# Will this change to a Trainium2 kernel pass its check?

The kernel runs 3 model parts in a row (fnetb, mingru, cerebras) on the 8 cores of one Trainium2 chip. It is written with Tile and Bass and kept as a source tree under src/, which a build step joins into one file. The check builds it, runs it in the instruction-level simulator with the race detector on, and compares the outputs with a reference. The source before the change passes.

## The change

~~~diff
--- a/src/plan.py
+++ b/src/plan.py
@@ -28,8 +28,8 @@
     rows.insert(rows.index(down[3]), lambda: core.stream.keep(DEEP))
     deep, shallow = (lambda: core.stream.keep(DEEP)), (lambda: core.stream.keep(DEPTH))
     rows += [*gates[1:3], shallow, *gates[3:], *keys(2, 4), *y, *o, *keys(4, 7), deep, *gated[:2], *early(0, 2), *keys(7, 10), *gated[2:], shallow]
-    rows += [*gated_down, *early(2, 4), deep, *early(4, 8), *keys(10, 14), shallow, *keys(14, 16), *heads[:2], ("block sent",), *heads[2:3], ("rows sent",)]
-    rows += [*heads[3:6], *later(8, 12), *heads[6:], *later(12, 16), *dense[:4]]
+    rows += [*gated_down, *early(2, 4), deep, *early(4, 8), *keys(10, 14), shallow, *keys(14, 16), *later(8, 10), ("block sent",), *heads[:2], ("rows sent",)]
+    rows += [*heads[2:6], *later(10, 12), *heads[6:], *later(12, 16), *dense[:4]]
     rows += [("mixed",), lambda: core.stream.cut_at(SHORT), *dense[4:7], ("summed",), *dense[7:9], lambda: core.stream.cut_at(RUN), *dense[9:]]
     core.stream.list(rows)
 
--- a/src/schedule.py
+++ b/src/schedule.py
@@ -126,29 +126,29 @@
     wait(c.ACT, *c.rows_sent)
     ready = turn_over(c, 2, summed, mingru.EPS, False, mem["xt0"], mingru.MLP_GAIN, keep=mem["keep"], idle=16, function=F.Silu)
     counts = gated.up(c, mem["xt0"], ready)
+    preload(c, F.Sqrt)
     c.stream.pump()
     sums.send(c, 3, blocks.product(c, 0, counts), s=0)
     c.marks["block sent"] = c.sum_sent
     c.stream.pump()
-    second = blocks.product(c, 1, counts)
-    c.keys.flip("adadada")
-    return second
-def hand_over(c, second):
+    c.keys.flip("adadadada")
+    return counts
+def hand_over(c, counts):
     summed = sums.receive(c, 3)
     rows = c.mem["rows"]
     a, d = sums.copy(c, 0, rows, [n for _, n in summed])
+    c.second = blocks.product(c, 1, counts)
     wait(c.POOL, *c.links.cast.now)
     wait(c.POOL, c.act, a)
     wait(c.POOL, c.dve, d)
     of = lambda t, r: t[64 * (r % 2) : 64 * (r % 2) + 64]
     c.marks["rows sent"] = c.pool, c.links.fan_out(c.links.rows, c.mem["row_in"][:], lambda r: of(rows[:], r))
     c.stream.pump()
-    counted = norm.stats(c, [rows[:, 0:384], rows[:, 384:768]], cerebras.EPS, True, [(c.act, a), (c.dve, d)])
-    wait(c.POOL, *counted[0])
+    counted = norm.stats(c, [rows[:, 0:384], rows[:, 384:768]], cerebras.EPS, True, [(c.act, a), (c.dve, d)], quick=True)
+    wait(c.POOL, *counted[1])
     stat = c.mem["stat"][:, 0:4]
     v = c.links.fan_out(c.links.stats, c.mem["stat_in"][:, 0:4], lambda r: of(stat, r), (c.links.rows, c.links.stats))
     x_slice, row_in = c.mem["x_slice"], c.mem["row_in"]
-    c.second_sent = c.dve, sums.send(c, 4, second)[1]
     c.sliced = c.links.swap(c.links.slices, lambda h: x_slice[64 * h : 64 * h + 64, :], lambda r: row_in[:, 192 * (r % 4) : 192 * (r % 4) + 192])
     c.holds(c.pool, *c.names("rows", "row_in", "x_slice", "stat", "stat_in"))
     c.holds(c.dve, rows)
@@ -156,10 +156,11 @@
 def attention(c, arrived):
     mem = c.mem
     c.stream.pump()
-    c.keys.flip("aaaaaaaddad")
+    c.keys.flip("adadadada")
     assert c.keys.n == BANKS
     c.stream.pump()
     normalized = intake.normalize(c, arrived)
+    c.second_sent = c.dve, sums.send(c, 4, c.second)[1]
     warm(c, 24)
     ready = intake.flip(c, normalized)
     warm(c, 6)
~~~

## Review

The diff moves send 4, the second product and key flips, adds a preload, makes the statistics quick and reorders the stream plan. The question here is what surrounds the changed functions in src/schedule.py.

~~~text
$ cat -n src/schedule.py | sed -n '115,194p'
115	    counts = trail.trail(c, carry.combine(c, received), prepared)
116	    c.stream.pump()
117	    product = lambda s: out.product(c, s, "go", 6, lambda f: (c.dve, counts[s, f]), "out_bias")
118	    sums.send(c, 2, product(1))
119	    preload(c, F.Sqrt)
120	    product(0)
121	def gated_part(c):
122	    mem = c.mem
123	    c.keys.flip("adada")
124	    summed = sums.receive(c, 2)
125	    c.stream.pump()
126	    wait(c.ACT, *c.rows_sent)
127	    ready = turn_over(c, 2, summed, mingru.EPS, False, mem["xt0"], mingru.MLP_GAIN, keep=mem["keep"], idle=16, function=F.Silu)
128	    counts = gated.up(c, mem["xt0"], ready)
129	    c.stream.pump()
130	    sums.send(c, 3, blocks.product(c, 0, counts), s=0)
131	    c.marks["block sent"] = c.sum_sent
132	    c.stream.pump()
133	    second = blocks.product(c, 1, counts)
134	    c.keys.flip("adadada")
135	    return second
136	def hand_over(c, second):
137	    summed = sums.receive(c, 3)
138	    rows = c.mem["rows"]
139	    a, d = sums.copy(c, 0, rows, [n for _, n in summed])
140	    wait(c.POOL, *c.links.cast.now)
141	    wait(c.POOL, c.act, a)
142	    wait(c.POOL, c.dve, d)
143	    of = lambda t, r: t[64 * (r % 2) : 64 * (r % 2) + 64]
144	    c.marks["rows sent"] = c.pool, c.links.fan_out(c.links.rows, c.mem["row_in"][:], lambda r: of(rows[:], r))
145	    c.stream.pump()
146	    counted = norm.stats(c, [rows[:, 0:384], rows[:, 384:768]], cerebras.EPS, True, [(c.act, a), (c.dve, d)])
147	    wait(c.POOL, *counted[0])
148	    stat = c.mem["stat"][:, 0:4]
149	    v = c.links.fan_out(c.links.stats, c.mem["stat_in"][:, 0:4], lambda r: of(stat, r), (c.links.rows, c.links.stats))
150	    x_slice, row_in = c.mem["x_slice"], c.mem["row_in"]
151	    c.second_sent = c.dve, sums.send(c, 4, second)[1]
152	    c.sliced = c.links.swap(c.links.slices, lambda h: x_slice[64 * h : 64 * h + 64, :], lambda r: row_in[:, 192 * (r % 4) : 192 * (r % 4) + 192])
153	    c.holds(c.pool, *c.names("rows", "row_in", "x_slice", "stat", "stat_in"))
154	    c.holds(c.dve, rows)
155	    return v
156	def attention(c, arrived):
157	    mem = c.mem
158	    c.stream.pump()
159	    c.keys.flip("aaaaaaaddad")
160	    assert c.keys.n == BANKS
161	    c.stream.pump()
162	    normalized = intake.normalize(c, arrived)
163	    warm(c, 24)
164	    ready = intake.flip(c, normalized)
165	    warm(c, 6)
166	    q, k = heads.query_and_key(c, ready)
167	    preload(c, F.Exp)
168	    multiplied = scores.multiply(c, q, k)
169	    blocks.second(c)
170	    scored = scores.cached(c, c.keys, q)
171	    new = scores.new(c, multiplied)
172	    c.stream.pump()
173	    d, a, spread = weights.rows(c, scored, new)
174	    v = heads.value(c)
175	    ready = weights.columns(c, d, a)
176	    mix.new(c, spread, v)
177	    mixed = mix.cached(c, ready)
178	    preload(c, F.Sqrt)
179	    mix.exchange(c, mixed)
180	    c.stream.pump()
181	def dense_part(c):
182	    output.exchange(c, output.project(c))
183	    c.stream.pump()
184	    c.holds(c.pool, *c.parts[0])
185	    wait(c.POOL, *c.dve.now)
186	    send_rows(c, 1, lambda r: c.mem["keep" if r % 2 else "rows"][:])
187	    warm(c, 90)
188	    ready = widen.flip(c, widen.normalize(c))
189	    preload(c, F.Gelu_apprx_tanh)
190	    warm(c, 12)
191	    dense.exchange(c, dense.shares(c, ready))
192	    c.holds(c.pool, *c.parts[1])
193	    warm(c, 30)
194	    last.finish(c, dense.total(c), c.third)
~~~

Schedule.py lines 146 and 147 wait for counted[0], which the change replaces with quick=True and counted[1]. The question here is what norm.stats returns with and without quick, and which engines write the stat tile.

~~~text
$ cat -n src/common/norm.py | sed -n '1,76p'
1	from concourse import mybir
2	from src.common.consts import EPS
3	from src.common.rsqrt import rsqrt
4	from src.common.tick import wait
5	A = mybir.AluOpType
6	IDENTITY, SQRT = mybir.ActivationFunctionType.Identity, mybir.ActivationFunctionType.Sqrt
7	def halves(core):
8	    return [core.bank[h][:, 0:384] for h in (0, 1)]
9	def stats(core, pieces, eps, centred, ready=(), keep=None, of="", quick=False):
10	    c, raw = core, core.mem["raw" + of]
11	    for i in (0, 1):
12	        if ready:
13	            wait(c.DVE, *ready[i])
14	        if keep is not None:
15	            if i:
16	                wait(c.DVE, c.act, a)
17	            wait(c.ACT, *((c.dve, v) if i else ready[1]))
18	            a = c.act.by(c.ACT.copy(keep[:, 384 * (1 - i) : 384 * (1 - i) + 384], pieces[1 - i]))
19	        v = c.dve.by(c.DVE.bn_stats(raw[:, 6 * i : 6 * i + 6], pieces[i]))
20	    if keep is not None:
21	        c.holds(c.act, keep)
22	        c.kept = a
23	    wait(c.DVE, c.dve, v)
24	    c.holds(c.dve, raw)
25	    return aggregate(c, raw[:], eps, centred, of, quick)
26	def aggregate(core, raw, eps, centred, of="", quick=False):
27	    c, st = core, core.mem["stat" + of]
28	    v = c.dve.by(c.DVE.bn_aggr(st[:, 0:2], raw))
29	    wait(c.DVE, c.dve, v)
30	    if not centred:
31	        v = c.dve.by(c.DVE.scalar_tensor_tensor(st[:, 1:2], st[:, 0:1], st[:, 0:1], st[:, 1:2], op0=A.mult, op1=A.add))
32	        wait(c.DVE, c.dve, v)
33	    if quick:
34	        return quick_root(c, v, eps, centred, of)
35	    v = rsqrt(c, st[:, 1:2], eps, st)
36	    if centred:
37	        wait(c.DVE, c.dve, v)
38	        v = c.dve.by(c.DVE.tensor_scalar(st[:, 3:4], st[:, 0:1], st[:, 2:3], -1.0, op0=A.mult, op1=A.mult))
39	    c.holds(c.dve, st)
40	    return (c.dve, v), (c.dve, v)
41	def quick_root(core, v, eps, centred, of=""):
42	    c, st, i = core, core.mem["stat" + of], EPS.index(eps)
43	    wait(c.ACT, c.dve, v)
44	    a = c.act.by(c.ACT.activation(st[:, 4:5], st[:, 1:2], SQRT, bias=c.mem["eps"][:, i : i + 1], scale=1.0))
45	    wait(c.DVE, c.act, a)
46	    v = n = c.dve.by(c.DVE.reciprocal(st[:, 2:3], st[:, 4:5]))
47	    if centred:
48	        wait(c.DVE, c.dve, v)
49	        n = c.dve.by(c.DVE.tensor_scalar(st[:, 3:4], st[:, 0:1], st[:, 2:3], -1.0, op0=A.mult, op1=A.mult))
50	    c.holds(c.dve, st)
51	    c.holds(c.act, st, c.mem["eps"])
52	    return (c.dve, v), (c.dve, n)
53	def on_dve(core, out, piece, centred, of=""):
54	    c, st = core, core.mem["stat" + of]
55	    if centred:
56	        return c.dve.by(c.DVE.tensor_scalar(out, piece, st[:, 0:1], st[:, 2:3], op0=A.subtract, op1=A.mult))
57	    return c.dve.by(c.DVE.tensor_scalar(out, piece, st[:, 2:3], None, op0=A.mult))
58	def on_act(core, out, piece, centred, of=""):
59	    c, st = core, core.mem["stat" + of]
60	    return c.act.by(c.ACT.activation(out, piece, IDENTITY, bias=st[:, 3:4] if centred else 0.0, scale=st[:, 2:3]))
61	def diagonal(core, ready):
62	    c, st, diag = core, core.mem["stat"], core.mem["diag"]
63	    wait(c.DVE, *ready[0])
64	    v = c.dve.by(c.DVE.tensor_scalar(diag[:], c.mem["ident"][:], st[:, 2:3], None, op0=A.mult))
65	    c.holds(c.dve, st, diag, c.mem["ident"])
66	    return v
67	def scale(core, pieces, centred, ready, of=""):
68	    c, st, rows, n = core, core.mem["stat" + of], core.mem["rows" + of], pieces[0].shape[1]
69	    wait(c.ACT, *ready[1])
70	    wait(c.DVE, *ready[0])
71	    wait(c.DVE, c.act, c.kept)
72	    a = on_act(c, rows[:, n:768], pieces[1], centred, of)
73	    d = on_dve(c, rows[:, 0:n], pieces[0], centred, of)
74	    c.holds(c.dve, st, rows)
75	    c.holds(c.act, st, rows)
76	    return d, a
~~~

Schedule.py line 151 sends sum 4 in hand_over, and the change moves this send behind intake.normalize. The question here is what sums.send, receive and copy read, write and count in src/common/sums.py.

~~~text
$ cat -n src/common/sums.py | sed -n '1,45p'
1	from src.common.tick import wait
2	def product(core, s, terms):
3	    c, counts = core, []
4	    for h in (0, 1):
5	        for i, (lhsT, rhs, ready) in enumerate(terms):
6	            if ready:
7	                wait(c.PE, *ready)
8	            ins = c.PE.matmul(c.bank[2 * s + h][:, 0:384], lhsT=lhsT, rhs=rhs(h), start=i == 0, stop=i == len(terms) - 1)
9	        counts.append(c.pe.by(ins))
10	    c.holds(c.pe, c.bank[2 * s], c.bank[2 * s + 1])
11	    return counts
12	def copy(core, s, out, counts):
13	    c = core
14	    wait(c.ACT, c.pe, counts[0])
15	    a = c.act.by(c.ACT.copy(out[:, 0:384], c.bank[2 * s][:, 0:384]))
16	    wait(c.DVE, c.pe, counts[1])
17	    d = c.dve.by(c.DVE.tensor_copy(out[:, 384:768], c.bank[2 * s + 1][:, 0:384]))
18	    c.holds(c.act, out, c.bank[2 * s])
19	    c.holds(c.dve, out, c.bank[2 * s + 1])
20	    return a, d
21	def send(core, e, counts, s=1):
22	    c, out, into = core, core.mem["send"], core.mem[f"recv{e}"]
23	    for eng in (c.ACT, c.DVE):
24	        wait(eng, *c.links.sent.now)
25	    a, d = copy(c, s, out, counts)
26	    wait(c.POOL, c.act, a)
27	    wait(c.POOL, c.dve, d)
28	    c.sum_sent = c.pool, c.links.to_pair(c.links.pair[e], c.links.sent, into[:], out[:])
29	    c.holds(c.pool, into, out)
30	    return a, d
31	def receive(core, e):
32	    c, counts, came = core, [], core.mem[f"recv{e}"]
33	    wait(c.PE, *c.links.pair[e].now)
34	    for h in (0, 1):
35	        ins = c.PE.matmul(c.bank[h][:, 0:384], lhsT=c.mem["ident"][:], rhs=came[:, 384 * h : 384 * h + 384], start=False, stop=True, skip_group_check=True)
36	        counts.append((c.pe, c.pe.by(ins)))
37	    c.holds(c.pe, came, c.mem["ident"], c.bank[0], c.bank[1])
38	    return counts
39	def share(core, e, xt, ready):
40	    c = core
41	    for tick, n in ready:
42	        wait(c.POOL, tick, n)
43	    c.links.to_pair(c.links.shared[e], c.links.lent, xt[:, 1], xt[:, 0])
44	    c.holds(c.pool, xt)
45	    return [ready, [c.links.shared[e].now]]
~~~

Schedule.py lines 130, 133 and 169 call product and second of blocks. The question here is which PSUM banks the second product takes, and which semaphores it waits on, in src/mingru/blocks.py.

~~~text
$ cat -n src/mingru/blocks.py | sed -n '1,28p'
1	from concourse import bass, mybir
2	from src.common import sums
3	from src.common.tick import wait
4	ADD = mybir.AluOpType.add
5	def mark_own(core):
6	    c, own, ident = core, core.mem["own"], core.mem["ident"]
7	    v = c.dve.by(c.DVE.memset(own[:], 0.0))
8	    wait(c.DVE, c.dve, v)
9	    c.dve.by(c.DVE.tensor_copy(own[:].rearrange("p b t -> p (b t)")[:, bass.ds(c.slots[0][0], 128)], ident[:]))
10	    c.holds(c.dve, own, ident)
11	def product(core, b, counts):
12	    c, mem = core, core.mem
13	    w, terms = c.stream.use(*(f"md{k}" for k in range(4))), []
14	    for f in range(8):
15	        rhs = lambda h, f=f: w[f // 2][:, f % 2, 384 * h : 384 * h + 384]
16	        terms.append((mem["hidden"][:, f, 128 * b : 128 * b + 128], rhs, (c.dve, counts[f // 2, 1])))
17	    terms.append((mem["own"][:, b, :], lambda h: mem["keep"][:, 384 * h : 384 * h + 384], c.owned))
18	    done = sums.product(c, b, terms)
19	    c.holds(c.pe, *c.names("hidden", "own", "keep"))
20	    if b:
21	        c.stream.free(*(f"md{k}" for k in range(4)))
22	    return done
23	def second(core):
24	    c, mem = core, core.mem
25	    wait(c.DVE, *c.links.pair[4].now)
26	    wait(c.DVE, *c.second_sent)
27	    c.dve.by(c.DVE.tensor_tensor(mem["keep"][:], mem["send"][:], mem["recv4"][:], op=ADD))
28	    c.holds(c.dve, *c.names("keep", "send", "recv4"))
~~~

Schedule.py lines 134, 159 and 160 flip keys by letters and then assert c.keys.n against BANKS. The question here is what a letter does and what BANKS equals, in src/cerebras/keys.py.

~~~text
$ cat -n src/cerebras/keys.py | sed -n '1,27p'
1	from src.common import ring
2	from src.common.tick import wait
3	BANKS = 48
4	class Keys:
5	    def __init__(self, core):
6	        self.core, self.n = core, 0
7	    def flip(self, engines):
8	        c = self.core
9	        out = c.mem["flipped_keys"][:]
10	        for letter in engines:
11	            i, part = divmod(self.n, 3)
12	            w, at = c.stream.use(f"key{i}"), 4 + self.n % 4
13	            bank = ring.take(c, at)
14	            for s in range(4):
15	                to = bank[:].rearrange("p (f s n) -> p s f n", f=4, s=4)[:, s]
16	                ins = c.PE.matmul(to, lhsT=w[:, part, 128 * s : 128 * s + 128], rhs=c.mem["ident"][:].rearrange("p (f n) -> p f n", f=4), start=True, stop=True)
17	            v = c.pe.by(ins)
18	            c.holds(c.pe, bank, c.mem["ident"], c.stream.by_name[f"key{i}"].tensor)
19	            if part == 2:
20	                c.stream.free(f"key{i}")
21	            eng, tick = (c.ACT, c.act) if letter == "a" else (c.DVE, c.dve)
22	            wait(eng, c.pe, v)
23	            piece = out[:, 4 * self.n : 4 * self.n + 4, :].rearrange("p f s -> p (f s)")
24	            tick.by(eng.copy(piece, bank[:]) if letter == "a" else eng.tensor_copy(piece, bank[:]))
25	            ring.done(c, at, tick)
26	            c.holds(tick, c.mem["flipped_keys"])
27	            self.n += 1
~~~

The move puts send 4 between intake.normalize and intake.flip, and banks 2 and 3 stay live until its copies. The question here is which engines normalize and flip use, and which banks and waits they take, in src/cerebras/intake.py.

~~~text
$ cat -n src/cerebras/intake.py | sed -n '1,31p'
1	from src.common import norm
2	from src.common.flip import gained
3	from src.common.tick import wait
4	from src.cerebras.config import BIAS, GAIN
5	def normalize(core, arrived):
6	    c, x = core, core.mem["row_in"]
7	    for eng in (c.DVE, c.ACT):
8	        wait(eng, c.pool, arrived)
9	    counts = norm.scale(c, [x[:, 0:512], x[:, 512:768]], True, [(c.pool, arrived)] * 2, of="_in")
10	    c.holds(c.dve, x)
11	    c.holds(c.act, x)
12	    return counts
13	def flip(core, counts):
14	    c, mem, ready = core, core.mem, {}
15	    wait(c.PE, c.dve, counts[0])
16	    wait(c.PE, c.act, counts[1])
17	    flipped = []
18	    for h in (0, 1):
19	        for i in range(3):
20	            at = 128 * (3 * h + i)
21	            ins = c.PE.matmul(c.bank[h][:, 64 * i : 64 * i + 64], lhsT=mem["rows_in"][:, at : at + 128], rhs=mem["ident"][0:64, 0:64], start=True, stop=True)
22	        flipped.append(c.pe.by(ins))
23	    for h, eng, tick in ((0, c.DVE, c.dve), (1, c.ACT, c.act)):
24	        wait(eng, c.pe, flipped[h])
25	        for i in range(3):
26	            for j in (3 * h + i, 6 + 3 * h + i):
27	                ins = gained(c, h, mem["h_t"][:, j, :], c.bank[h][:, 64 * i : 64 * i + 64], c.columns.col(GAIN, j), c.columns.col(BIAS, j))
28	                ready[j] = (tick, tick.by(ins))
29	        c.holds(tick, mem["h_t"], c.bank[h], mem["cols"])
30	    c.holds(c.pe, *c.names("rows_in", "ident"), c.bank[0], c.bank[1])
31	    return {j: ready[j] for i in range(3) for j in (i, 6 + i, 3 + i, 9 + i)}
~~~

blocks.py lines 25 to 27 show that second writes the sum of send and recv4 into keep after waits on pair 4 and on second_sent, a DVE count, whereas sums.py line 15 lets ACT write half of send. The ACT half of the send 4 copy has no direct wait in blocks.second, line 26. The question here is whether query_and_key in src/cerebras/heads.py makes DVE wait on a later ACT count, and which banks it takes.

~~~text
$ cat -n src/cerebras/heads.py | sed -n '1,49p'
1	from concourse import mybir
2	from src.common import ring
3	from src.common.ready import nudge
4	from src.common.tick import wait
5	from src.cerebras.config import K_BIAS, Q_BIAS
6	A = mybir.AluOpType
7	IDENTITY = mybir.ActivationFunctionType.Identity
8	def of_head(ap, i):
9	    return ap.rearrange("p (b h) -> p h b", h=3)[:, i]
10	def query_and_key(core, ready):
11	    c, mem, counts, order = core, core.mem, {}, list(ready)
12	    for bank, n in ((2, "q"), (3, "k")):
13	        w = c.stream.use(*(f"c{n}{k}" for k in range(3)))
14	        for i in range(3):
15	            for k in order:
16	                wait(c.PE, *ready[k])
17	                lhsT, first, last = w[k // 4][:, k % 4, 128 * i : 128 * i + 128], k == order[0], k == order[-1]
18	                ins = c.PE.matmul(c.bank[bank][:, 64 * i : 64 * i + 64], lhsT=lhsT, rhs=mem["h_t"][:, k, :], start=first, stop=last)
19	                if bank + i == 2 and not last:
20	                    nudge(c)
21	        counts[n] = c.pe.by(ins)
22	        c.stream.free(*(f"c{n}{k}" for k in range(3)))
23	    wait(c.ACT, c.pe, counts["q"])
24	    wait(c.DVE, c.pe, counts["k"])
25	    for i in range(3):
26	        at = slice(64 * i, 64 * i + 64)
27	        a = c.ACT.activation(of_head(mem["q_t"][:], i), c.bank[2][:, at], IDENTITY, bias=c.columns.col(Q_BIAS, i), scale=1.0)
28	        d = c.DVE.tensor_scalar(of_head(mem["k_t"][:], i), c.bank[3][:, at], c.columns.col(K_BIAS, i), None, op0=A.add)
29	    c.act.by(a)
30	    c.dve.by(d)
31	    c.holds(c.pe, mem["h_t"], c.bank[2], c.bank[3])
32	    c.holds(c.act, mem["q_t"], mem["cols"], c.bank[2])
33	    c.holds(c.dve, mem["k_t"], mem["cols"], c.bank[3])
34	    return c.act.n, c.dve.n
35	def value(core):
36	    c, mem, out = core, core.mem, ring.take(core, 4)[0:64, 0:384]
37	    w = c.stream.use(*(f"cv{k}" for k in range(3)))
38	    wait(c.PE, *c.last.now)
39	    c.PE.matmul(out, lhsT=mem["ones"][:, 0:64], rhs=mem["v_bias"][:], start=True, stop=False)
40	    for k in range(12):
41	        ins = c.PE.matmul(out, lhsT=mem["h_t"][:, k, :], rhs=w[k // 4][:, k % 4, :], start=False, stop=k == 11)
42	    v = c.pe.by(ins)
43	    c.stream.free(*(f"cv{k}" for k in range(3)))
44	    wait(c.ACT, c.pe, v)
45	    c.act.by(c.ACT.copy(mem["new_v"][:], out))
46	    ring.done(c, 4, c.act)
47	    c.holds(c.pe, *c.names("h_t", "ones", "v_bias"), c.bank[4])
48	    c.holds(c.act, mem["new_v"])
49	    return c.act.n
~~~

Schedule.py lines 168 and 169 run scores.multiply just before blocks.second. The question here is whether multiply in src/cerebras/scores.py makes DVE wait on an ACT count that follows the ACT copy into send.

~~~text
$ cat -n src/cerebras/scores.py | sed -n '1,33p'
1	from concourse import mybir
2	from src.common.tick import wait, waits
3	from src.cerebras.keys import BANKS
4	A = mybir.AluOpType
5	def cached(core, keys, q):
6	    c, mem = core, core.mem
7	    assert keys.n == BANKS
8	    wait(c.PE, c.act, q)
9	    for i in range(4, 8):
10	        waits(c.PE, c.evacuated[i])
11	    for f in range(192):
12	        ins = c.PE.matmul(c.bank[1][:, f : f + 1], lhsT=mem["flipped_keys"][:, f, :], rhs=mem["q_t"][:, f : f + 1], start=True, stop=True)
13	    wait(c.DVE, c.pe, c.pe.by(ins))
14	    c.holds(c.pe, *c.names("flipped_keys", "q_t"), c.bank[1])
15	    v = c.dve.by(c.DVE.tensor_copy(mem["scores"][:], c.bank[1][:, 0:192]))
16	    c.holds(c.dve, mem["scores"], c.bank[1])
17	    return v
18	def multiply(core, q, k):
19	    c, mem = core, core.mem
20	    wait(c.DVE, c.act, q)
21	    wait(c.DVE, c.dve, k)
22	    v = c.dve.by(c.DVE.tensor_tensor(mem["qk"][:], mem["q_t"][:], mem["k_t"][:], op=A.mult))
23	    c.holds(c.dve, *c.names("q_t", "k_t", "qk"))
24	    return v
25	def new(core, multiplied):
26	    c, mem = core, core.mem
27	    wait(c.PE, c.dve, multiplied)
28	    for i in range(3):
29	        lhsT = mem["qk"][:].rearrange("p (b h) -> p h b", h=3)[:, i]
30	        ins = c.PE.matmul(c.bank[2][0:64, i : i + 1], lhsT=lhsT, rhs=mem["ones32"][:], start=True, stop=True)
31	    v = c.pe.by(ins)
32	    c.holds(c.pe, *c.names("qk", "ones32"), c.bank[2])
33	    return v
~~~

In intake.py line 31 tile 0 comes first and is a DVE count, so PE may write bank 2 before the ACT copy in send. The question here is whether gained in flip.py adds an ACT wait.

~~~text
$ cat -n src/common/flip.py | sed -n '1,30p'
1	from concourse import mybir
2	from src.common.tick import wait, waits
3	A = mybir.AluOpType
4	IDENTITY = mybir.ActivationFunctionType.Identity
5	def gained(core, act, out, piece, gain, bias):
6	    if act:
7	        return core.ACT.activation(out, piece, IDENTITY, bias=bias if bias is not None else 0.0, scale=gain)
8	    if bias is None:
9	        return core.DVE.tensor_scalar(out, piece, gain, None, op0=A.mult)
10	    return core.DVE.tensor_scalar(out, piece, gain, bias, op0=A.mult, op1=A.add)
11	def flip(core, xt, ready, rows, by, gain, bias=None):
12	    c, split, flipped = core, 3 if bias else 4, []
13	    waits(c.PE, ready)
14	    for h, chunks in ((0, range(split)), (1, range(split, 6))):
15	        for i, j in enumerate(chunks):
16	            ins = c.PE.matmul(c.bank[h][:, 128 * i : 128 * i + 128], lhsT=rows[:, 128 * j : 128 * j + 128], rhs=by[:], start=True, stop=True)
17	        flipped.append(c.pe.by(ins))
18	    c.holds(c.pe, rows, by)
19	    for h, eng, tick in ((0, c.DVE, c.dve), (1, c.ACT, c.act)):
20	        wait(eng, c.pe, flipped[h])
21	        wait(eng, *c.links.lent.now)
22	        if not (h or bias):
23	            piece, gains = c.bank[0][:].rearrange("p (j t) -> p j t", j=4), c.columns.span(gain, 0, 4)
24	            ins = c.DVE.tensor_tensor(xt[:, 0, 0:4, :], piece, gains.unsqueeze(2).broadcast_to([128, 4, 128]), op=A.mult)
25	        else:
26	            for i, j in enumerate(range(split, 6) if h else range(split)):
27	                ins = gained(c, h, xt[:, 0, j, :], c.bank[h][:, 128 * i : 128 * i + 128], c.columns.col(gain, j), c.columns.col(bias, j) if bias else None)
28	        tick.by(ins)
29	        c.holds(tick, xt, c.bank[h], c.mem["cols"])
30	    return [c.dve.now, c.act.now]
~~~

Schedule.py lines 163 and 165 warm PE between normalize and query_and_key. The question here is which bank warm and nudge write and whether either makes PE wait on ACT, in src/common/ready.py.

~~~text
$ cat -n src/common/ready.py | sed -n '1,15p'
1	from src.common import ring
2	def warm(core, n):
3	    ident, out = core.mem["ident"][:], ring.take(core, 4 + core.keys.n % 4)[:].rearrange("p (f n) -> p f n", f=4)
4	    for _ in range(n // 4):
5	        core.PE.matmul(out, lhsT=ident, rhs=ident.unsqueeze(1).broadcast_to([128, 4, 128]), start=True, stop=True)
6	def nudge(core):
7	    ident = core.mem["ident"][:]
8	    core.PE.matmul(ring.take(core, 7)[:, 0:128], lhsT=ident, rhs=ident, start=True, stop=True)
9	def spare(core):
10	    core.dve.by(core.DVE.memset(core.mem["spare"][:], 0.0))
11	    core.holds(core.dve, core.mem["spare"])
12	def preload(core, function):
13	    c, spare = core, core.mem["spare"]
14	    c.act.by(c.ACT.activation(spare[:, 1:2], spare[:, 0:1], function))
15	    c.holds(c.act, spare)
~~~

The waits read so far go through wait and waits with an engine, a tick and a count. The question here is whether src/common/tick.py adds or skips any wait beyond the one named.

~~~text
$ cat -n src/common/tick.py | sed -n '1,21p'
1	class Tick:
2	    def __init__(self, tc, name, fresh=False):
3	        self.sem = tc.alloc_semaphore(name, fresh=fresh)
4	        self.name, self.n, self.base, self.seen = name, 0, 0, {}
5	    def by(self, ins, k=1):
6	        ins.then_inc(self.sem, k)
7	        self.n += k
8	        return self.n
9	    def arrives(self, k):
10	        self.n += k
11	        return self.n
12	    @property
13	    def now(self):
14	        return self, self.n
15	def wait(eng, tick, value):
16	    if value > max(tick.base, tick.seen.get(id(eng), 0)):
17	        eng.wait_ge(tick.sem, value - tick.base)
18	        tick.seen[id(eng)] = value
19	def waits(eng, pairs):
20	    for tick, value in pairs:
21	        wait(eng, tick, value)
~~~

Keys.py lines 13 and 25 take and release banks 4 to 7 by ring.take and ring.done. The question here is what waits ring.take places on PE, since those could order PE behind ACT work.

~~~text
$ cat -n src/common/ring.py | sed -n '1,7p'
1	from src.common.tick import waits
2	def take(core, i):
3	    waits(core.PE, core.evacuated[i])
4	    return core.bank[i]
5	def done(core, i, tick):
6	    core.evacuated[i] = [tick.now]
7	    core.holds(tick, core.bank[i])
~~~

Tick.py, ring.py and ready.py add no later ACT wait: banks 4 and 7 were evacuated before send 4, and gained has no wait. So PE may overwrite bank 2, read by ACT, unordered.

## Verdict

1. The change delays product(1), moves send 4 behind intake.normalize, reorders Pool and the stream, makes the statistics quick and flips two of the 48 key pieces earlier.
2. Keys: 7+11 and 9+9 both give 18. Closed.
3. Statistics: counted[1] follows the last DVE write of stat (norm.py line 49). Likely closed; cerebras.EPS itself was not read.
4. send read by DVE in second: scores.py line 20 waits for an ACT count after the copy. Closed.
5. Bank 2 weighs most. sums.py line 15 has ACT read bank 2. Before, this preceded ACT's normalize, whose count PE awaits at intake.py line 16. Now it follows that count. intake.py line 31 orders tiles 0, 6, 3, and tiles 0 and 6 are DVE counts. heads.py lines 16 to 18 therefore let PE write bank 2 for tiles 0 and 6 before it waits for ACT at tile 3. warm and nudge await evacuations of banks 4 and 7 from before the send. Nothing orders the read and the write: data race.

Forecast: data race.

## The check

~~~text
tile_stack_fnetb_mingru_cerebras.py: 52 modules, 1790 lines
E   concourse.bass_interp.WorkerRaceCondition: Worker process crashed during simulation: 1 (exit code 1), 2 (exit code 1), 3 (exit code 1), 4 (exit code 1), 5 (exit code 1), 7 (exit code 1), 8 (exit code 1)
E   Worker 1 raised bass_rust.PsumBankConflict: PSUM bank conflict (core 0): PE WRITE(bank2) and the earlier Activation READ(bank2) both use PSUM bank 2, partitions 0-31, and nothing orders them: the earlier instruction is Activation instruction #142 and engine PE is only synchronized with Activation instructions through #141. Two engines may not access one 2048-byte PSUM bank within the same 32-partition quadrant at the same time, reads included and whether or not their bytes overlap (here partitions 0-127 on Activation and 0-127 on PE): the bank is one single-ported RAM per partition and the hardware does not arbitrate. On trn2 the NEFF runs to completion and NRT reports TRAINIUM_NC_ERROR_TYPE_PSUM_COLLISION (NRT_EXEC_COMPLETED_WITH_ERR, code 1004), a colliding read can return corrupted data and a colliding Activation or DVE write is mostly dropped; measured for every pairing of a PE write, an Activation read or write and a DVE read or write in one block, clean across quadrants and across banks. Order the two with a semaphore wait, or put them on different banks. (neuron-cc's sched
E   Prior Instruction I-6610 : ACT TensorCopy wait:S[sent]>=64 out=[dt.bfloat16@timed_kernel/send_105_set:[[768, 128], [1, 384]]] in=[dt.float32@bank2_set:[[512, 128], [1, 384]]]  update:S[act]++1 layer=timed_kernel
E   Current Instruction I-6910 :  PE Matmult wait:S[dve]>=139 out=[dt.float32@bank2_set:[[512, 128], [1, 64]]] in=[dt.bfloat16@timed_kernel/h_t_160_set:[[768, 128], [1, 64]], dt.bfloat16@timed_kernel/cq0_4885_set:[[1536, 128], [1, 128]]] start_tensor_calc=True stop_tensor_calc=False tile_size=(128, 128) tile_position=(0, 0)  layer=timed_kernel
E   Prior READ AP: PhysicalAccessPattern(ap=[[512, 128], [1, 384]], offset=0, dtype=dt.float32, dynamic_ap_info=None, memref='bank2', memsetref='bank2_set', shape_register=None, bass_ap=None)
E   Current WRITE AP: PhysicalAccessPattern(ap=[[512, 128], [1, 64]], offset=0, dtype=dt.float32, dynamic_ap_info=None, memref='bank2', memsetref='bank2_set', shape_register=None, bass_ap=None)
E   Prior Instruction Traceback:
E     File "test_sim_stack_fnetb_mingru_cerebras.py", line 1161, in test_tile_stack_fnetb_mingru_cerebras
E       _rtest()
E     File "test_sim_stack_fnetb_mingru_cerebras.py", line 867, in test_tile_stack_fnetb_mingru_cerebras
E       _ret = tile_stack_fnetb_mingru_cerebras_kernel(tc, ins, outs)
E     File "src/main.py:17, in tile_stack_fnetb_mingru_cerebras_kernel
E       schedule__run(tc, ins, outs)
E     File "src/schedule.py:25, in schedule__run
E       schedule__attention(c, schedule__hand_over(c, schedule__gated_part(c)))
E     File "src/schedule.py:163, in schedule__attention
E       c.second_sent = c.dve, common_sums__send(c, 4, c.second)[1]
E     File "src/common/sums.py:25, in common_sums__send
E       a, d = common_sums__copy(c, s, out, counts)
E     File "src/common/sums.py:15, in common_sums__copy
E       a = c.act.by(c.ACT.copy(out[:, 0:384], c.bank[2 * s][:, 0:384]))
E   Current Instruction Traceback:
E     File "test_sim_stack_fnetb_mingru_cerebras.py", line 1161, in test_tile_stack_fnetb_mingru_cerebras
E       _rtest()
E     File "test_sim_stack_fnetb_mingru_cerebras.py", line 867, in test_tile_stack_fnetb_mingru_cerebras
E       _ret = tile_stack_fnetb_mingru_cerebras_kernel(tc, ins, outs)
E     File "src/main.py:17, in tile_stack_fnetb_mingru_cerebras_kernel
E       schedule__run(tc, ins, outs)
E     File "src/schedule.py:25, in schedule__run
E       schedule__attention(c, schedule__hand_over(c, schedule__gated_part(c)))
E     File "src/schedule.py:167, in schedule__attention
E       q, k = cerebras_heads__query_and_key(c, ready)
E     File "src/cerebras/heads.py:18, in cerebras_heads__query_and_key
E       ins = c.PE.matmul(c.bank[bank][:, 64 * i : 64 * i + 64], lhsT=lhsT, rhs=mem["h_t"][:, k, :], start=first, stop=last)
E   (The other workers' errors are in this exception's `raised`, and on stderr.)
1 failed
~~~

## Finding the cause

The verdict run confirmed the data race: a PsumBankConflict on bank 2 between the ACT copy of send 4 and the first PE matmul of query_and_key. The question here is whether check.log names any other conflict for the remaining workers.

~~~text
$ grep -rnE 'Worker [0-9]+ raised|(RaceCondition|SemaphoreRace|BankConflict).*:' check.log
407:E   concourse.bass_interp.WorkerRaceCondition: Worker process crashed during simulation: 1 (exit code 1), 2 (exit code 1), 3 (exit code 1), 4 (exit code 1), 5 (exit code 1), 7 (exit code 1), 8 (exit code 1)
408:E   Worker 1 raised bass_rust.PsumBankConflict: PSUM bank conflict (core 0): PE WRITE(bank2) and the earlier Activation READ(bank2) both use PSUM bank 2, partitions 0-31, and nothing orders them: the earlier instruction is Activation instruction #142 and engine PE is only synchronized with Activation instructions t
~~~

The traceback of the run places the send at src/schedule.py line 163 and query_and_key at line 167. The question here is the exact text of the changed lines of attention, where a PE wait on the ACT count of the copy could stand.

~~~text
$ cat -n src/schedule.py | sed -n '121,172p'
121	def gated_part(c):
122	    mem = c.mem
123	    c.keys.flip("adada")
124	    summed = sums.receive(c, 2)
125	    c.stream.pump()
126	    wait(c.ACT, *c.rows_sent)
127	    ready = turn_over(c, 2, summed, mingru.EPS, False, mem["xt0"], mingru.MLP_GAIN, keep=mem["keep"], idle=16, function=F.Silu)
128	    counts = gated.up(c, mem["xt0"], ready)
129	    preload(c, F.Sqrt)
130	    c.stream.pump()
131	    sums.send(c, 3, blocks.product(c, 0, counts), s=0)
132	    c.marks["block sent"] = c.sum_sent
133	    c.stream.pump()
134	    c.keys.flip("adadadada")
135	    return counts
136	def hand_over(c, counts):
137	    summed = sums.receive(c, 3)
138	    rows = c.mem["rows"]
139	    a, d = sums.copy(c, 0, rows, [n for _, n in summed])
140	    c.second = blocks.product(c, 1, counts)
141	    wait(c.POOL, *c.links.cast.now)
142	    wait(c.POOL, c.act, a)
143	    wait(c.POOL, c.dve, d)
144	    of = lambda t, r: t[64 * (r % 2) : 64 * (r % 2) + 64]
145	    c.marks["rows sent"] = c.pool, c.links.fan_out(c.links.rows, c.mem["row_in"][:], lambda r: of(rows[:], r))
146	    c.stream.pump()
147	    counted = norm.stats(c, [rows[:, 0:384], rows[:, 384:768]], cerebras.EPS, True, [(c.act, a), (c.dve, d)], quick=True)
148	    wait(c.POOL, *counted[1])
149	    stat = c.mem["stat"][:, 0:4]
150	    v = c.links.fan_out(c.links.stats, c.mem["stat_in"][:, 0:4], lambda r: of(stat, r), (c.links.rows, c.links.stats))
151	    x_slice, row_in = c.mem["x_slice"], c.mem["row_in"]
152	    c.sliced = c.links.swap(c.links.slices, lambda h: x_slice[64 * h : 64 * h + 64, :], lambda r: row_in[:, 192 * (r % 4) : 192 * (r % 4) + 192])
153	    c.holds(c.pool, *c.names("rows", "row_in", "x_slice", "stat", "stat_in"))
154	    c.holds(c.dve, rows)
155	    return v
156	def attention(c, arrived):
157	    mem = c.mem
158	    c.stream.pump()
159	    c.keys.flip("adadadada")
160	    assert c.keys.n == BANKS
161	    c.stream.pump()
162	    normalized = intake.normalize(c, arrived)
163	    c.second_sent = c.dve, sums.send(c, 4, c.second)[1]
164	    warm(c, 24)
165	    ready = intake.flip(c, normalized)
166	    warm(c, 6)
167	    q, k = heads.query_and_key(c, ready)
168	    preload(c, F.Exp)
169	    multiplied = scores.multiply(c, q, k)
170	    blocks.second(c)
171	    scored = scores.cached(c, c.keys, q)
172	    new = scores.new(c, multiplied)
~~~

The printed lines of check.log name the bank 2 conflict of core 0 and no other conflict, and the listing shows attention from line 156 as far as line 172, where the listing stops. The question is whether one PE wait on the ACT copy before query_and_key lets the kernel pass.

The message names PsumBankConflict: PE WRITE(bank2) against the earlier Activation READ(bank2), ACT instruction #142, while PE is synchronized through #141. The read is the ACT copy of send 4 (sums.py line 15), which src/schedule.py line 163 now places after intake.normalize. PE waits for the ACT count of normalize (intake.py line 16), one ahead of the copy. Query_and_key then takes tile 0 first, a DVE count (intake.py line 31), and the matmul of heads.py line 18 overwrites bank 2 with just that wait (S[dve]>=139). Before the change, send 4 in hand_over preceded normalize on ACT, so the wait for normalize covered the copy. Line 163 set it off. The patch keeps the late send and makes PE await the copy.

~~~diff
--- a/src/schedule.py
+++ b/src/schedule.py
@@ -160,10 +160,12 @@
     assert c.keys.n == BANKS
     c.stream.pump()
     normalized = intake.normalize(c, arrived)
-    c.second_sent = c.dve, sums.send(c, 4, c.second)[1]
+    copied, d = sums.send(c, 4, c.second)
+    c.second_sent = c.dve, d
     warm(c, 24)
     ready = intake.flip(c, normalized)
     warm(c, 6)
+    wait(c.PE, c.act, copied)
     q, k = heads.query_and_key(c, ready)
     preload(c, F.Exp)
     multiplied = scores.multiply(c, q, k)
~~~

The kernel likely passes. The wait orders the ACT read of bank 2 before the first PE write there, and bank 3 is already ordered through the DVE count of tile 0. The outputs likely match the reference, since the arithmetic of the statistics changes only in the way the root is taken.

~~~text
tile_stack_fnetb_mingru_cerebras.py: 52 modules, 1792 lines
Relative error of output 0 in the simulator: 3.646e-03
Relative error of output 1 in the simulator: 6.559e-03
Relative error of output 2 in the simulator: 7.588e-03
1 passed
~~~

The fix was run again with one part left out at a time (lines of the changed kernel):
- src/schedule.py:163: needed; without it: E   NameError: name 'copied' is not defined
- src/schedule.py:167: needed; without it: E   concourse.bass_interp.WorkerRaceCondition: Worker process crashed during simulation: 1 (exit code 1), 2 (exit code 1), 3 (exit code 1), 5 (exit code 1)

## Why

The change moves send 4 in src/schedule.py behind intake.normalize. Its ACT copy (src/common/sums.py line 15) reads bank 2. PE waits for the ACT count of normalize (src/cerebras/intake.py line 16), which now precedes that copy. In src/cerebras/heads.py line 18, the first matmul of query_and_key writes bank 2 after a wait on DVE for tile 0. The run reported PsumBankConflict on bank 2: the read was ACT instruction #142, while PE was synchronized only through #141. With a PE wait on the copy's ACT count before query_and_key, the check passed; without that wait, it ended in WorkerRaceCondition again.

Here query_and_key's first write to bank 2 held when PE had awaited an ACT count at or after send 4's copy from that bank, and failed when the awaited count lay before that copy.

Read before the verdict: src/schedule.py:115-194, src/common/norm.py:1-76, src/common/sums.py:1-45, src/mingru/blocks.py:1-28, src/cerebras/keys.py:1-27, src/cerebras/intake.py:1-31, src/cerebras/heads.py:1-49, src/cerebras/scores.py:1-33, src/common/flip.py:1-30, src/common/ready.py:1-15, src/common/tick.py:1-21, src/common/ring.py:1-7.
